# Will this change to a Trainium2 kernel pass its check?

The kernel runs 3 model parts in a row (ditl, mixerb, mamba370) on the 8 cores of one Trainium2 chip. It is written with Tile and Bass and kept as a source tree under src/, which a build step joins into one file. The check builds it, runs it in the instruction-level simulator with the race detector on, and compares the outputs with a reference. The source before the change passes.

## The change

~~~diff
--- a/src/main.py
+++ b/src/main.py
@@ -27,7 +27,7 @@
         with tc.tile_critical(name="layers", done=done):
             done.update(schedule.emit(k))
         store(nc, outs[0][256:512, :], t.y0f1)
+        store(nc, outs[1], t.y1f)
         store(nc, outs[0][0:256, :], t.y0f0)
-        store(nc, outs[1], t.y1f)
         store(nc, outs[2], t.y2f, nc.scalar)
 
--- a/src/mamba370/order.py
+++ b/src/mamba370/order.py
@@ -18,6 +18,7 @@
     conv.project(k, c, v0)
     conv.keep_on_act(k, c, put)
     decay.exponential(k, c)
+    filler(k, c)
     conv.keep_on_act(k, c, get)
     decay.softplus(k, c)
     conv.taps(k, c, put)
@@ -54,7 +55,6 @@
     decay.mask_second(k, c, 6)
     link.transposes(k, c, 2, ready)
     decay.fades(k, c, 1, 6)
-    filler(k, c)
     link.link(k, c, 0)
     link.values(k, c, 2)
     gate.tanh(k, c, 1)
--- a/src/schedule.py
+++ b/src/schedule.py
@@ -23,10 +23,10 @@
     def load(first, last, behind):
         k.sp.wait_ge(getattr(k.L, behind), LEFT)
         stream.issue(k, k.sp, bundles, first, last)
-    stream.issue(k, k.sp, bundles, dcfg.L_WMA, dcfg.L_WV)
+    stream.issue(k, k.sp, bundles, dcfg.L_WMA, dcfg.L_WMB)
     ditl_front(k, c)
     k.sp.wait_ge(k.DVE, c.ident)
-    load(dcfg.L_WV, dcfg.L_WDN, "modA")
+    load(dcfg.L_WMB, dcfg.L_WDN, "modA")
     load(dcfg.L_WDN, dcfg.END, "mix1b")
     ditl_back(k, c)
     k.sp.wait_ge(k.PE, c.mod_read)
@@ -136,6 +136,7 @@
             norm2.statistics(k, c, 0, 2)
             norm2.emit(k, c, 0, 2, 7)
             finish.prepare(k, c, 0)
+            mfold.token_rows(k, c, 1, 5)
         else:
             mlp.down(k, c, 0, 0, c.hid0, (2, 3))
             mfold.bias(k, c, 1, 5)
@@ -150,7 +151,6 @@
         if b == 0:
             mlp.up(k, c, 0, (4, 5))
             c.hid0 = c.hid
-            mfold.token_rows(k, c, 1, 2)
         else:
             mlp.down(k, c, 0, 1, c.hid0, (4, 5))
             bfold.vectors(k, c, 2)
@@ -167,6 +167,6 @@
 def while_norm_travels(k, c):
     channel_mlp.send(k, c, 1, k.t.y1f)
 def filler(k, c):
-    finish.emit(k, c, 0, 1)
+    finish.emit(k, c, 0, 5)
     finish.send(k, c, 0)
 
~~~

## Review

The diff moves filler, the L_WMB load split, token_rows and two stores. Read src/schedule.py lines 1 to 80, around its first hunk: which loads go out before and after the wait on modA?

~~~text
$ cat -n src/schedule.py | sed -n '1,80p'
1	from src.common import exchange, setup, stream, warm
2	from src.common.exchange import ARRIVED, LEFT
3	from src.common.kit import ALU, start_counts
4	from src.ditl import attention, config as dcfg, finish, mlp, modulation as mod, norm1, norm2, oproj, qkv
5	from src.mamba370 import config as bcfg, fold as bfold, order as mamba
6	from src.mixerb import channel_mlp, channel_norm, config as mcfg, fold as mfold, token_mix, token_norm
7	ARRIVALS = ["first", "modA", "modB", "mix1a", "mix1b", "mix0a", "mix0b", "h21", "h20", "rs1a", "rs1b", "rs0a", "rs0b", "y01", "y00",
8	            "th0", "th1", "c0a", "c0b", "c1a", "c1b", "xn0", "xn1", "xT", "ba", "bb", "y2"]
9	CREDITS = ["rows"]
10	GATES = ["modA", "mix1b", "h21"]
11	def all_loads(k, pid):
12	    return dcfg.loads(k, pid) + mcfg.loads(k) + bcfg.loads(k, pid)
13	def emit(k):
14	    c = start_counts(k)
15	    c.wcu, c.y0, c.turned1 = [0, 0], [0, 0], [0] * 4
16	    t = k.t
17	    static = all_loads(k, 0)
18	    k.at = stream.table([len(b) for b in static])
19	    stream.issue(k, k.act, static, 0, dcfg.ON_ACT)
20	    stream.issue(k, k.sp, static, dcfg.ON_ACT, dcfg.L_WMA)
21	    pid = k.sp.partition_id()
22	    bundles = all_loads(k, pid)
23	    def load(first, last, behind):
24	        k.sp.wait_ge(getattr(k.L, behind), LEFT)
25	        stream.issue(k, k.sp, bundles, first, last)
26	    stream.issue(k, k.sp, bundles, dcfg.L_WMA, dcfg.L_WV)
27	    ditl_front(k, c)
28	    k.sp.wait_ge(k.DVE, c.ident)
29	    load(dcfg.L_WV, dcfg.L_WDN, "modA")
30	    load(dcfg.L_WDN, dcfg.END, "mix1b")
31	    ditl_back(k, c)
32	    k.sp.wait_ge(k.PE, c.mod_read)
33	    load(mcfg.FIRST, mcfg.l_down(0), "h21")
34	    x = mixer(k, c)
35	    k.sp.wait_ge(k.X.th0, ARRIVED)
36	    stream.issue(k, k.sp, bundles, mcfg.l_down(0), mcfg.l_down(1))
37	    k.sp.wait_ge(k.X.th1, ARRIVED)
38	    stream.issue(k, k.sp, bundles, mcfg.l_down(1), len(bundles))
39	    mamba.run(k, c, x, while_norm_travels, filler)
40	    e = k.pool
41	    for n in ("first", "y01", "y00", "xn1", "y2"):
42	        e.wait_ge(getattr(k.X, n), ARRIVED)
43	    e.wait_ge(k.sent, c.sent)
44	    e.wait_ge(k.D.rows, LEFT)
45	    e.wait_ge(k.DVE, c.dve)
46	    e.wait_ge(k.ACT, c.act)
47	    e.wait_ge(k.PE, c.pe)
48	    e.nop().then_inc(k.end, 1)
49	    stored = {"y0f1": "y01", "y0f0": "y00", "y1f": "xn1", "y2f": "y2"}
50	    done = {(getattr(k.X, x), ARRIVED): [getattr(t, n)[:]] for n, x in stored.items()}
51	    done[(k.end, 1)] = [getattr(t, n)[:] for n in vars(t) if n not in stored] + [k.banks[:]]
52	    return done
53	def ditl_front(k, c):
54	    t = k.t
55	    setup.first(k, c)
56	    exchange.gather_slots(k, c, t.heard[:2], t.mhalf[:2], "first")
57	    setup.rest(k, c)
58	    mod.silu_cond(k, c)
59	    norm1.stats_on_act(k, c, 0)
60	    norm1.stats(k, c, 1)
61	    g = c.pool
62	    norm1.stats(k, c, 2)
63	    norm1.scale(k, c, 0, g - 1, k.act, ALU.add)
64	    norm1.scale(k, c, 1, g, k.act)
65	    norm1.stats(k, c, 3)
66	    mod.product(k, c, t.wmA, 2, dcfg.L_WMA, 4)
67	    at = c.pe
68	    mod.columns(k, c, dcfg.L_WMA, t.vrowA2[:], t.vcolA[:, 8:10], 5)
69	    k.dve.wait_ge(k.DVE, c.dve)
70	    mod.send(k, c, t.mineA, t.mA, t.vcolA[:, dcfg.BMA:dcfg.BMA + 2], 4, at, "modA")
71	    warm.spin(k, c, 2, 7)
72	    norm1.scale(k, c, 2, g + 1, None)
73	    norm1.scale(k, c, 3, g + 2, k.act)
74	    norm1.copy_on_dve(k, c, 2)
75	    mod.columns(k, c, dcfg.L_VB, t.vrowB[:], t.vcolB[:, 0:22], 5)
76	    c.vcolB = c.dve
77	    warm.spin(k, c, 2, 7)
78	    norm1.modulate(k, c)
79	    qkv.keys_and_queries(k, c)
80	    qkv.values(k, c, (0,))
~~~

Lines 26 to 30 show one load bundle range going out before ditl_front and the rest behind modA, then mix1b, with the wait on c.ident at line 28 between. From the hunks at 136 and 150: where do token_rows and the calls around it stand?

~~~text
$ cat -n src/schedule.py | sed -n '81,160p'
81	    attention.scores(k, c, 1)
82	    qkv.values(k, c, (1, 2, 3))
83	    attention.weigh(k, c, 1, second_modulation, qkv.copy_values)
84	    oproj.project(k, c, 1, 0, 5, (0, 1))
85	    oproj.project(k, c, 1, 1, 4, (2, 3))
86	def second_modulation(k, c):
87	    t = k.t
88	    mod.product(k, c, t.wmB, 4, dcfg.L_WMB, 0)
89	    c.mod_read = c.pe
90	    mod.columns(k, c, dcfg.L_WMB, t.vrowB2[:], t.vcolB[:, 22:26], 1)
91	    k.dve.wait_ge(k.DVE, c.dve)
92	    mod.send(k, c, t.mineB, t.mB, t.vcolB[:, dcfg.BMB:dcfg.BMB + 4], 0, c.mod_read, "modB")
93	def ditl_back(k, c):
94	    bfold.constants(k, c)
95	    oproj.own_rows(k, c, 1, 7)
96	    own = c.pe
97	    qkv.queries(k, c)
98	    mod.gathered(k, c)
99	    warm.spin(k, c, 2, 0)
100	    mod.along_rows(k, c, mod.GATE1, 1)
101	    c.rows1 = (k.ACT, c.act)
102	    oproj.prepare(k, c, 1, 7, own, c.rows1)
103	    oproj.owner(k, c, 1, 4)
104	    mod.along_rows(k, c, mod.SCALE2, 6)
105	    c.rows_norm = (k.ACT, c.act)
106	    norm2.statistics(k, c, 1, 2)
107	    norm2.emit(k, c, 1, 2, 5)
108	    attention.prepare(k, c, 0)
109	    oproj.own_rows(k, c, 0, 5)
110	    oproj.prepare(k, c, 0, 5, c.pe, c.rows1)
111	    mod.along_rows(k, c, mod.GATE2, 6)
112	    c.rows2 = (k.ACT, c.act)
113	    finish.prepare(k, c, 1)
114	    attention.transposes(k, c)
115	    warm.spin(k, c, 3, 5)
116	    mlp.up(k, c, 1, (2, 3))
117	    hid = c.hid
118	    attention.results(k, c, 0)
119	    mlp.down(k, c, 1, 0, hid, (0, 1))
120	    mlp.down(k, c, 1, 1, hid, (4, 5))
121	    mfold.columns(k, c, 6)
122	    mfold.token_rows(k, c, 0, 2)
123	    oproj.project(k, c, 0, 0, 7, (2, 3))
124	    oproj.project(k, c, 0, 1, 7, (2, 3))
125	    finish.emit(k, c, 1, 1)
126	def mixer(k, c):
127	    t = k.t
128	    x, sums, full, arrival = t.y01[:96, :], t.yss1[:96, :], t.y0f1, k.X.y01
129	    for b in mcfg.BLOCKS:
130	        token_norm.emit(k, c, b, x, sums, 3)
131	        if b == 0:
132	            finish.send(k, c, 1)
133	            mfold.bias(k, c, 0, 5)
134	            mfold.gain(k, c, 0)
135	            oproj.owner(k, c, 0, 6)
136	            norm2.statistics(k, c, 0, 2)
137	            norm2.emit(k, c, 0, 2, 7)
138	            finish.prepare(k, c, 0)
139	        else:
140	            mlp.down(k, c, 0, 0, c.hid0, (2, 3))
141	            mfold.bias(k, c, 1, 5)
142	            mfold.gain(k, c, 1)
143	        token_mix.emit(k, c, b, full, arrival, x_first=b == 1)
144	        if b == 1:
145	            exchange.await_credits(k, "rows")
146	        warm.spin(k, c, 7, 2)
147	        channel_norm.emit(k, c, b)
148	        warm.spin(k, c, 2, 2)
149	        channel_mlp.emit(k, c, b)
150	        if b == 0:
151	            mlp.up(k, c, 0, (4, 5))
152	            c.hid0 = c.hid
153	            mfold.token_rows(k, c, 1, 2)
154	        else:
155	            mlp.down(k, c, 0, 1, c.hid0, (4, 5))
156	            bfold.vectors(k, c, 2)
157	            bfold.diagonals(k, c)
158	        channel_mlp.owner(k, c, b, 3)
159	        if b == 0:
160	            k.pool.wait_ge(k.PE, c.pe)
~~~

The bounds L_WMA, L_WMB, L_WV, L_WDN in the hunk of src/schedule.py set which bundles are hoisted. This grep over src/ asks where these indices are defined, in which order they count, and which readers wait on them.

~~~text
$ grep -rnE 'L_WMB|L_WMA|L_WV\b|L_WDN|L_VB|ON_ACT|\bEND\b|wmB\b|wmA\b|\bwv\b' src
src/ditl/config.py:7:L_COND, L_X, L_WMA, L_WK, L_WQ, L_VB, L_WV, L_WMB, L_PICK, L_WO, L_WUP, L_WDN = 0, (3, 4, 1, 2), 5, 6, 7, 8, 9, 10, 11, 12, 13, 14
src/ditl/config.py:8:ON_ACT = 3
src/ditl/config.py:9:END = 15
src/ditl/config.py:25:        [(t.wmA[:], wm[:, :, bass.ds(pid * 256, 256)]), (t.vrowA2[:], rows(g("b_mod")[bass.ds(pid * 256, 256)]))],
src/ditl/config.py:29:        [(t.wv[:], chunks(g("w_v")))],
src/ditl/config.py:30:        [(t.wmB[:], wm[:, :, bass.ds(pid * 512 + 2048, 512)]), (t.vrowB2[:], rows(g("b_mod")[bass.ds(pid * 512 + 2048, 512)]))],
src/ditl/mlp.py:25:    wait(k, p, cfg.L_WDN)
src/ditl/plan.py:2:MODULATION = [("wmA", [128, 8, 256], BF16), ("wmB", [128, 8, 512], BF16)]
src/ditl/plan.py:5:    ("wv", [128, 8, 128], BF16), ("wo", [128, 1024], BF16), ("wup", [128, 8, 512], BF16), ("wdn", [128, 4, 1024], BF16),
src/ditl/qkv.py:37:        wait(k, p, cfg.L_WV)
src/ditl/qkv.py:38:        wait(k, p, cfg.L_VB)
src/ditl/qkv.py:43:            mm = p.matmul(out, lhsT=t.hT[:, kk, tt * 128:tt * 128 + 128], rhs=t.wv[:, kk, :], start=False, stop=kk == 7 and tt == 3)
src/mixerb/config.py:6:FIRST = before.END
src/mixerb/config.py:8:END = FIRST + 7
src/schedule.py:19:    stream.issue(k, k.act, static, 0, dcfg.ON_ACT)
src/schedule.py:20:    stream.issue(k, k.sp, static, dcfg.ON_ACT, dcfg.L_WMA)
src/schedule.py:26:    stream.issue(k, k.sp, bundles, dcfg.L_WMA, dcfg.L_WV)
src/schedule.py:29:    load(dcfg.L_WV, dcfg.L_WDN, "modA")
src/schedule.py:30:    load(dcfg.L_WDN, dcfg.END, "mix1b")
src/schedule.py:66:    mod.product(k, c, t.wmA, 2, dcfg.L_WMA, 4)
src/schedule.py:68:    mod.columns(k, c, dcfg.L_WMA, t.vrowA2[:], t.vcolA[:, 8:10], 5)
src/schedule.py:75:    mod.columns(k, c, dcfg.L_VB, t.vrowB[:], t.vcolB[:, 0:22], 5)
src/schedule.py:88:    mod.product(k, c, t.wmB, 4, dcfg.L_WMB, 0)
src/schedule.py:90:    mod.columns(k, c, dcfg.L_WMB, t.vrowB2[:], t.vcolB[:, 22:26], 1)
src/mamba370/config.py:8:L_VEC, L_W, L_WO = before.END, before.END + 1, before.END + 2
~~~

The change hoists bundle L_WV, index 9 in src/ditl/config.py:7, whose line 29 writes t.wv, ahead of the c.ident and modA waits. src/schedule.py has token_rows at line 153 and finish.emit at 125. Grep over src/ asks: where are the plan lists placed in memory?

~~~text
$ grep -rnE 'MODULATION|plan\.|"wv"|\bident\b|def (place|tiles|overlay|alloc)|SHARED|OVER|y0f0|BANK' src
src/ditl/plan.py:2:MODULATION = [("wmA", [128, 8, 256], BF16), ("wmB", [128, 8, 512], BF16)]
src/ditl/plan.py:5:    ("wv", [128, 8, 128], BF16), ("wo", [128, 1024], BF16), ("wup", [128, 8, 512], BF16), ("wdn", [128, 4, 1024], BF16),
src/ditl/plan.py:24:RESULT = [("y0f1", [128, 8, 256], BF16), ("y0f0", [128, 8, 256], BF16)]
src/ditl/attention.py:4:T_BANK = (4, 7)
src/ditl/attention.py:28:        p.wait_ge(*(c.bank[T_BANK[u]] if u < 2 else (k.DVE, d0 + C_AT[u - 2])))
src/ditl/attention.py:30:            mm = p.transpose(bf16(k, T_BANK[u % 2])[:, kt * 128:kt * 128 + 128], pr[:, u, kt * 128:kt * 128 + 128], t.id[:])
src/ditl/attention.py:36:        v.tensor_copy(pT[:, 0, u % 2].rearrange("p t c -> p (t c)"), bf16(k, T_BANK[u % 2], 512)).then_inc(k.DVE, 1)
src/ditl/attention.py:86:        p.wait_ge(*c.bank[T_BANK[b]])
src/ditl/attention.py:90:                mm = p.transpose(bf16(k, T_BANK[b])[:, (u % 2) * 512 + kt * 128:(u % 2) * 512 + kt * 128 + 128], k.t.pr[:, u, kt * 128:kt * 128 + 128], k.t.id[:])
src/ditl/attention.py:99:        v.tensor_copy(t.pT[:, i].rearrange("p u t c -> p (u t c)"), bf16(k, T_BANK[i])).then_inc(k.DVE, 1)
src/ditl/attention.py:101:        c.bank[T_BANK[i]] = (k.DVE, d0 + 2 * i + 1)
src/ditl/modulation.py:8:    k.pe.wait_ge(k.DVE, c.ident)
src/main.py:30:        store(nc, outs[0][0:256, :], t.y0f0)
src/schedule.py:28:    k.sp.wait_ge(k.DVE, c.ident)
src/schedule.py:49:    stored = {"y0f1": "y01", "y0f0": "y00", "y1f": "xn1", "y2f": "y2"}
src/common/warm.py:4:    k.pe.wait_ge(k.DVE, c.ident)
src/common/setup.py:22:    c.dve = c.ident = d0 + 2
src/mamba370/decay.py:10:    k.act.wait_ge(k.DVE, c.ident)
src/mamba370/order.py:32:    conv.tanh(k, c, 0, conv.BANK[put], c.tapped[put])
src/mamba370/order.py:33:    conv.tanh(k, c, 1, conv.BANK[get], c.tapped[get])
src/mamba370/order.py:34:    conv.silu(k, c, t.sT[:, put, :], 0, conv.BANK[put])
src/mamba370/order.py:35:    conv.silu(k, c, t.sT[:, get, :], 1, conv.BANK[get])
src/mamba370/order.py:47:    conv.tanh(k, c, 2, conv.BANK[v0], c.tapped[v0])
src/mamba370/order.py:48:    conv.tanh(k, c, 3, conv.BANK[v1], c.tapped[v1])
src/mamba370/order.py:49:    conv.silu(k, c, t.sT[:, v0, :], 2, conv.BANK[v0])
src/mamba370/order.py:50:    conv.silu(k, c, t.sT[:, v1, :], 3, conv.BANK[v1])
src/mamba370/gate.py:3:BANK = (7, 0)
src/mamba370/gate.py:5:    k.pe.wait_ge(*c.bank[BANK[pr]])
src/mamba370/gate.py:7:        mm = rms.matmul(k, f32(k, BANK[pr], 256), cfg.ZCOL + 128 * pr, kk)
src/mamba370/gate.py:12:    conv.tanh(k, c, 4 + pr, BANK[pr], c.gated[pr])
src/mamba370/gate.py:14:    conv.silu(k, c, k.t.gz[:, pr, :], 4 + pr, BANK[pr])
src/mamba370/conv.py:4:BANK = {ch: 1 + n for n, ch in enumerate(ORDER)}
src/mamba370/conv.py:6:    b = BANK[ch]
src/mamba370/conv.py:16:    k.act.copy(k.t.uT[:, ch, 3:259], f32(k, BANK[ch], 256)).then_inc(k.ACT, 1)
src/mamba370/conv.py:22:    k.dve.tensor_copy(k.t.uT[:, ch, 3:259], f32(k, BANK[ch], 256)).then_inc(k.DVE, 1)
src/mamba370/conv.py:26:    b = BANK[ch]
src/memory.py:6:RA = (0, dplan.MODULATION)
src/memory.py:7:RL = (0, bplan.LATE)
src/memory.py:8:RT = (6144, mplan.ROWS)
src/memory.py:9:RO = (end_of(RA), dplan.OUT)
(48 lines in all)
~~~

Lines 6 to 9 of src/memory.py start two plan lists at byte 0, one at 6144 and one at end_of(RA), and conv.BANK gives the n-th entry of ORDER, counted from 0, bank 1 plus n, but the placement of wv and y0f0 was not shown. Read src/memory.py whole: where do these lists start and which share space?

~~~text
$ cat -n src/memory.py | sed -n '1,60p'
1	from src.common import setup
2	from src.common.arena import end_of
3	from src.ditl import plan as dplan
4	from src.mamba370 import plan as bplan
5	from src.mixerb import plan as mplan
6	RA = (0, dplan.MODULATION)
7	RL = (0, bplan.LATE)
8	RT = (6144, mplan.ROWS)
9	RO = (end_of(RA), dplan.OUT)
10	RF = (RO[0], bplan.FADES)
11	R0 = (end_of(RO), setup.REGION + dplan.WEIGHTS + dplan.SMALL)
12	R1 = (end_of(R0), dplan.EARLY)
13	RM = (end_of(R0), mplan.ACTS)
14	R2 = (max(end_of(R1), end_of(RM)), dplan.of_half(1) + dplan.of_half(0))
15	R3 = (end_of(R2), dplan.RESULT + mplan.WEIGHTS + bplan.WEIGHTS)
16	RB = (R2[0], bplan.ACTS)
17	REGIONS = [RA, RL, RT, RO, RF, R0, R1, RM, R2, R3, RB]
~~~

Lines 6 to 17 of src/memory.py show RB, the mamba ACTS, starting at the same byte as R2, the per-half ditl tiles, and R0 holding setup.REGION and the ditl WEIGHTS without another base at its start. Read src/ditl/plan.py: which half tiles, RESULT and WEIGHTS entries does each list hold?

~~~text
$ cat -n src/ditl/plan.py | sed -n '1,40p'
1	from src.common.kit import BF16, F32
2	MODULATION = [("wmA", [128, 8, 256], BF16), ("wmB", [128, 8, 512], BF16)]
3	WEIGHTS = [
4	    ("wq", [128, 8, 128], BF16), ("wk", [128, 8, 128], BF16),
5	    ("wv", [128, 8, 128], BF16), ("wo", [128, 1024], BF16), ("wup", [128, 8, 512], BF16), ("wdn", [128, 4, 1024], BF16),
6	]
7	OUT = [(n + str(h), [128, 2, 1024], BF16) for h in (1, 0) for n in ("opart", "orecv")]
8	EARLY = [("x", [128, 4, 1024], BF16), ("xh", [128, 4, 1024], BF16), ("hT", [128, 8, 512], BF16)]
9	SMALL = [
10	    ("vrowA", [8, 128], BF16), ("vrowA2", [2, 128], BF16), ("vrowB", [22, 128], BF16), ("vrowB2", [4, 128], BF16), ("bv", [1, 128], BF16), ("vcolA", [128, 10], F32), ("vcolB", [128, 26], F32),
11	    ("sg", [128, 8], F32), ("sc", [128, 8], BF16), ("mineA", [128, 2], F32), ("mA", [128, 8, 2], F32), ("mineB", [128, 4], F32), ("mB", [128, 8, 4], F32),
12	    ("g1", [128, 8], F32), ("st", [128, 4, 2, 6], F32), ("mv", [128, 4, 2], F32), ("ve", [128, 4], F32), ("rs", [128, 4], F32),
13	    ("mcols", [128, 6, 8], F32), ("mhl", [128, 2, 6, 8], BF16), ("mrows", [128, 6, 256], F32), ("pick", [128, 48], BF16),
14	    ("bq8", [128, 1], F32), ("qT", [128, 512], BF16), ("kT", [128, 512], BF16), ("val", [128, 4, 128], BF16),
15	    ("pr", [128, 4, 512], BF16), ("pT", [128, 2, 2, 4, 128], BF16),
16	]
17	def of_half(h):
18	    return [(n + str(h), s, d) for n, s, d in (
19	        ("mx", [128, 4], F32), ("sm", [128, 4], F32), ("rc", [128, 4], F32), ("mix", [128, 2, 128], BF16), ("mixT", [128, 2, 128], BF16),
20	        ("xb", [128, 256], F32), ("x1", [128, 256], F32), ("xb2", [128, 256], F32), ("nss", [128, 3], F32), ("nsq", [128, 256], BF16),
21	        ("nvar", [128, 1], F32), ("nrs", [128, 1], F32), ("h2c", [128, 256], F32), ("h2n", [128, 256], BF16), ("h2T", [128, 8, 32], BF16),
22	        ("h2", [128, 8, 256], BF16), ("hid", [128, 4, 2, 128], BF16), ("part", [128, 2, 1024], BF16), ("recv", [128, 2, 1024], BF16),
23	        ("x2", [128, 256], F32), ("y0", [128, 256], BF16), ("yss", [128, 3], F32))]
24	RESULT = [("y0f1", [128, 8, 256], BF16), ("y0f0", [128, 8, 256], BF16)]
~~~

Lines 17 to 24 of src/ditl/plan.py give each half its own mix, hid, part, recv, x2, y0 and yss; wv lies in WEIGHTS of R0. RB also begins at R2. Read src/mamba370/plan.py: which tiles lie in ACTS, and what lies in LATE?

~~~text
$ cat -n src/mamba370/plan.py | sed -n '1,40p'
1	from src.common.kit import BF16, F32
2	from src.mamba370.config import WIDTH
3	WEIGHTS = [
4	    ("vrowS", [26, 128], BF16), ("vcolS", [128, 26], F32), ("wb", [128, 8, WIDTH], BF16),
5	    ("hb", [128, 3, 4], BF16), ("hbf", [128, 2, 4], F32), ("na", [128, 4], F32), ("euler", [128, 8], F32), ("skf", [128, 2], F32), ("dsk", [128, 2, 128], BF16),
6	    ("tri", [128, 256], BF16), ("uT", [128, 4, 260], BF16),
7	]
8	LATE = [("wo2", [128, 2, 1024], BF16), ("diag", [128, 4, 4, 128], BF16)]
9	FADES = [("D", [128, 4, 384], BF16), ("sg2", [128, 6, 256], F32), ("sT", [128, 4, 256], BF16), ("link", [128, 4, 384], BF16)]
10	ARRIVING = [("xT", [128, 8, 192], BF16), ("brecv", [128, 2, 1026], BF16), ("y2f", [128, 8, 256], BF16)]
11	ACTS = ARRIVING + [
12	    ("ysq1", [96, 256], BF16), ("yms", [96, 1], F32), ("yrs", [96, 1], F32), ("yxh", [96, 256], BF16), ("yxs", [128, 192], BF16),
13	    ("dT", [4, 256], F32), ("dz", [128, 2, 4], F32), ("da", [128, 2, 4], F32), ("de", [128, 2, 4], F32), ("junk2", [128, 4], F32), ("dt", [128, 2, 4], F32), ("dth", [128, 2, 4], F32), ("aa", [128, 2, 4], F32),
14	    ("ahi", [128, 2, 4], BF16), ("alo", [128, 2, 4], BF16), ("nrun", [128, 2, 4], F32), 
15	    ("Gm", [128, 384], BF16), ("vdt", [128, 2, 4, 64], BF16), ("gz", [128, 2, 256], BF16),
16	    ("yT", [128, 2, 256], BF16), ("ysq", [128, 2, 256], BF16), ("bpart", [128, 2, 1026], BF16), ("yr", [128, 256], BF16),
17	    ("bs2", [128, 4], F32), ("bro", [128, 1], F32), ("y2", [128, 256], BF16),
18	]
~~~

ARRIVING and ACTS start from R2, while LATE starts at byte 0 and, with 8192 bytes per partition, overlaps the ROWS that start at 6144. Read src/mamba370/order.py from line 1: which conv calls, bank numbers and DVE or ACT work stand around the new filler place after decay.exponential and its old place?

~~~text
$ cat -n src/mamba370/order.py | sed -n '1,75p'
1	from src.common import warm
2	from src.mamba370 import config as cfg, conv, decay, fold, gate, link, mix, out, rms
3	def run(k, c, x, travelling, filler):
4	    t = k.t
5	    c.projected, c.kept, c.tapped, c.tanh, c.gated, c.gz, c.spread, c.faded = ({} for _ in range(8))
6	    put, get, (v0, v1) = cfg.PUT, cfg.GET, cfg.VAL
7	    rms.emit(k, c, x, t.xss1[:, 1:2], 3, 4)
8	    travelling(k, c)
9	    out.residual(k, c, x)
10	    decay.logarithm(k, c)
11	    fold.weights(k, c)
12	    fold.rates(k, c)
13	    warm.spin(k, c, 12, 1)
14	    decay.columns(k, c)
15	    conv.project(k, c, put)
16	    decay.rows(k, c)
17	    conv.project(k, c, get)
18	    conv.project(k, c, v0)
19	    conv.keep_on_act(k, c, put)
20	    decay.exponential(k, c)
21	    conv.keep_on_act(k, c, get)
22	    decay.softplus(k, c)
23	    conv.taps(k, c, put)
24	    conv.taps(k, c, get)
25	    conv.project(k, c, v1)
26	    gate.project(k, c, 0)
27	    decay.running(k, c)
28	    decay.spread(k, c, 5)
29	    decay.negative(k, c)
30	    conv.keep_on_dve(k, c, v0)
31	    conv.keep_on_dve(k, c, v1)
32	    conv.tanh(k, c, 0, conv.BANK[put], c.tapped[put])
33	    conv.tanh(k, c, 1, conv.BANK[get], c.tapped[get])
34	    conv.silu(k, c, t.sT[:, put, :], 0, conv.BANK[put])
35	    conv.silu(k, c, t.sT[:, get, :], 1, conv.BANK[get])
36	    ready = c.dve
37	    gate.tanh(k, c, 0)
38	    gate.silu(k, c, 0)
39	    decay.fades(k, c, 0, 5)
40	    decay.spread(k, c, 6)
41	    conv.taps(k, c, v0)
42	    conv.taps(k, c, v1)
43	    decay.fades(k, c, 0, 6)
44	    link.product(k, c, 1, ready)
45	    link.quarter(k, c, 1)
46	    decay.mask_second(k, c, 5)
47	    conv.tanh(k, c, 2, conv.BANK[v0], c.tapped[v0])
48	    conv.tanh(k, c, 3, conv.BANK[v1], c.tapped[v1])
49	    conv.silu(k, c, t.sT[:, v0, :], 2, conv.BANK[v0])
50	    conv.silu(k, c, t.sT[:, v1, :], 3, conv.BANK[v1])
51	    ready = c.dve
52	    gate.project(k, c, 1)
53	    decay.fades(k, c, 1, 5)
54	    decay.mask_second(k, c, 6)
55	    link.transposes(k, c, 2, ready)
56	    decay.fades(k, c, 1, 6)
57	    filler(k, c)
58	    link.link(k, c, 0)
59	    link.values(k, c, 2)
60	    gate.tanh(k, c, 1)
61	    link.link(k, c, 1)
62	    gate.silu(k, c, 1)
63	    mix.mix(k, c, 0, 3)
64	    mix.mix(k, c, 1, 4)
65	    mix.gated(k, c, 0, 3, c.pe - 1)
66	    mix.gated(k, c, 1, 4, c.pe)
67	    mix.squares(k, c, 2)
68	    out.emit(k, c, (5, 6, 0, 7))
69	    warm.spin(k, c, 4, 3)
70	    out.owner(k, c, 1, 4)
~~~

Lines 15 to 31 of order.py put the new filler between decay.exponential and keep_on_act(get), with projections held undrained. Hazards now open: bank 5 reuse, token_rows overwriting rows of block 0 or wmB, L_WV's semaphore, ACTS under half 0. Read src/mixerb/fold.py: what does token_rows write, and does bias need it?

~~~text
$ cat -n src/mixerb/fold.py | sed -n '1,70p'
1	from src.common.kit import ALU, bf16, f32
2	from src.common.stream import wait
3	from src.mixerb import config as cfg
4	def columns(k, c, bank):
5	    t, d0 = k.t, c.dve
6	    wait(k, k.pe, cfg.L_VEC)
7	    k.pe.wait_ge(*c.bank[bank])
8	    k.pe.transpose(bf16(k, bank, 40), t.vrowM[:], t.id[:40, :40]).then_inc(k.PE, 1)
9	    k.dve.wait_ge(k.PE, c.pe + 1)
10	    k.dve.tensor_copy(t.vcolM[:], bf16(k, bank, 40)).then_inc(k.DVE, 1)
11	    k.dve.wait_ge(k.DVE, d0 + 1)
12	    for b in cfg.BLOCKS:
13	        at = cfg.PER_BLOCK * b + cfg.BC
14	        k.dve.tensor_copy(getattr(t, f"bcb{b}")[:], t.vcolM[:, at:at + 6]).then_inc(k.DVE, 1)
15	    c.pe, c.dve = c.pe + 1, d0 + 3
16	    c.vcolM = d0 + 3
17	    c.bank[bank] = (k.DVE, d0 + 1)
18	def token_rows(k, c, b, bank):
19	    t, p = k.t, k.pe
20	    wait(k, p, cfg.L_VEC)
21	    p.wait_ge(*c.bank[bank])
22	    for n in range(2):
23	        for q in range(3):
24	            mm = p.matmul(k.banks[32 * q:32 * q + 32, bank, n * 256:n * 256 + 256], lhsT=t.ones[0:1, 0:32], rhs=t.trow[:, 2 * b + n, q * 256:q * 256 + 256], start=True, stop=True)
25	    mm.then_inc(k.PE, 1)
26	    c.pe += 1
27	    k.act.wait_ge(k.PE, c.pe)
28	    k.act.copy(t.tgb[:, 2 * b:2 * b + 2, :].rearrange("p n c -> p (n c)"), f32(k, bank, 512, 96)).then_inc(k.ACT, 1)
29	    c.act = c.tgb = c.act + 1
30	    c.bank[bank] = (k.ACT, c.act)
31	def bias(k, c, b, bank):
32	    t, p, v = k.t, k.pe, k.dve
33	    w, bcb, col = getattr(t, f"wcu{b}"), getattr(t, f"bcb{b}"), cfg.PER_BLOCK * b
34	    wait(k, p, cfg.l_up(b))
35	    p.wait_ge(k.DVE, c.vcolM)
36	    p.wait_ge(*c.bank[bank])
37	    for m in range(3):
38	        for kk in range(6):
39	            mm = p.matmul(f32(k, bank)[:, m:m + 1], lhsT=w[:, kk, m * 128:m * 128 + 128], rhs=bcb[:, kk:kk + 1], start=kk == 0, stop=kk == 5)
40	    mm.then_inc(k.PE, 1)
41	    c.pe = c.raw = c.pe + 1
42	    v.wait_ge(k.PE, c.pe)
43	    v.tensor_tensor(getattr(t, f"bupf{b}")[:], f32(k, bank, 3), t.vcolM[:, col + cfg.BUP:col + cfg.BUP + 3], ALU.add).then_inc(k.DVE, 1)
44	    c.dve += 1
45	    c.bank[bank] = (k.DVE, c.dve)
46	def gain(k, c, b):
47	    t, v = k.t, k.dve
48	    w, col = getattr(t, f"wcu{b}"), cfg.PER_BLOCK * b + cfg.GC
49	    v.wait_ge(k.PE, c.raw)
50	    for kk in range(6):
51	        v.tensor_scalar(w[:, kk, :], w[:, kk, :], t.vcolM[:, col + kk:col + kk + 1], None, ALU.mult).then_inc(k.DVE, 1)
52	    c.dve += 6
53	    c.wcu[b] = c.dve
~~~

Lines 18 to 30 of src/mixerb/fold.py answer that token_rows writes t.tgb slots 2b to 2b+1, so block 1 does not touch block 0, and it waits on and sets c.bank; bias does not read tgb. Next the filler, from its diff line: does decay.py hold bank 5 across that place?

~~~text
$ cat -n src/mamba370/decay.py | sed -n '1,75p'
1	from src.common import exchange
2	from src.common.kit import ACT, ALU, f32
3	from src.mamba370 import config as cfg
4	from src.mamba370.rms import chunk
5	def flat(a):
6	    return a[:].rearrange("p i h -> p (i h)")
7	def both(a):
8	    return a.unsqueeze(1).to_broadcast([128, 2, 4])
9	def logarithm(k, c):
10	    k.act.wait_ge(k.DVE, c.ident)
11	    k.act.activation(k.t.junk2[:], k.t.one[:, 0:4], ACT.Ln).then_inc(k.ACT, 1)
12	    c.act += 1
13	def columns(k, c):
14	    t, p = k.t, k.pe
15	    p.wait_ge(k.X.xT, exchange.ARRIVED)
16	    p.wait_ge(k.DVE, c.wb)
17	    p.wait_ge(*c.bank[0])
18	    for kk in range(6):
19	        mm = p.matmul(f32(k, 0, 256, 4).rearrange("p (i r a) -> p i r a", i=2, r=8), lhsT=t.wb[:, kk, cfg.DTCOL:cfg.WIDTH], rhs=chunk(k, kk), start=kk == 0, stop=kk == 5)
20	    mm.then_inc(k.PE, 1)
21	    c.pe += 1
22	    k.dve.wait_ge(k.PE, c.pe)
23	    k.dve.tensor_copy(t.dT[:], f32(k, 0, 256, 4)).then_inc(k.DVE, 1)
24	    c.dve = c.dT = c.dve + 1
25	    c.bank[0] = (k.DVE, c.dve)
26	def rows(k, c):
27	    k.pe.wait_ge(k.DVE, c.dT)
28	    k.pe.wait_ge(*c.bank[7])
29	    for i in range(2):
30	        mm = k.pe.matmul(f32(k, 7)[:, 4 * i:4 * i + 4], lhsT=k.t.dT[:, 128 * i:128 * i + 128], rhs=k.t.id32[:4, :4], start=True, stop=True)
31	    mm.then_inc(k.PE, 1)
32	    c.pe = c.dt_rows = c.pe + 1
33	def exponential(k, c):
34	    t, v, d0 = k.t, k.dve, c.dve
35	    v.wait_ge(k.PE, c.dt_rows)
36	    v.tensor_tensor(t.dz[:], f32(k, 7, 8).rearrange("p (i h) -> p i h", i=2), both(t.hbf[:, 0, :]), ALU.add).then_inc(k.DVE, 1)
37	    v.wait_ge(k.DVE, d0 + 1)
38	    v.scalar_tensor_tensor(flat(t.da), flat(t.dz), -1.0, flat(t.dz), ALU.mult, ALU.min).then_inc(k.DVE, 1)
39	    k.pool.wait_ge(k.DVE, d0 + 2)
40	    k.pool.tensor_tensor(flat(t.de), t.euler[:], flat(t.da), ALU.pow).then_inc(k.POOL, 1)
41	    c.pool, c.dve = c.pool + 1, d0 + 2
42	    c.dt_exp = c.pool
43	    c.bank[7] = (k.DVE, d0 + 1)
44	def softplus(k, c):
45	    t, v, d0 = k.t, k.dve, c.dve
46	    k.act.wait_ge(k.POOL, c.dt_exp)
47	    k.act.activation(t.da[:], t.de[:], ACT.Ln, bias=1.0).then_inc(k.ACT, 1)
48	    c.act += 1
49	    v.wait_ge(k.ACT, c.act)
50	    v.scalar_tensor_tensor(flat(t.dt), flat(t.dz), 0.0, flat(t.da), ALU.max, ALU.add).then_inc(k.DVE, 1)
51	    v.wait_ge(k.DVE, d0 + 1)
52	    v.tensor_tensor(t.aa[:], t.dt[:], both(t.na[:]), ALU.mult).then_inc(k.DVE, 1)
53	    v.tensor_scalar(t.dth[:], t.dt[:], 0.5, None, ALU.mult).then_inc(k.DVE, 1)
54	    v.wait_ge(k.DVE, d0 + 2)
55	    v.tensor_copy(t.ahi[:], t.aa[:]).then_inc(k.DVE, 1)
56	    v.wait_ge(k.DVE, d0 + 4)
57	    v.tensor_tensor(t.alo[:], t.aa[:], t.ahi[:], ALU.subtract).then_inc(k.DVE, 1)
58	    c.dve = c.alo = d0 + 5
59	def running(k, c):
60	    t, p = k.t, k.pe
61	    p.wait_ge(k.DVE, c.alo)
62	    p.wait_ge(k.POOL, c.tri)
63	    p.wait_ge(*c.bank[0])
64	    for n, a in enumerate((t.ahi, t.alo)):
65	        p.matmul(f32(k, 0)[:, 0:4], lhsT=t.tri[:, 0:128], rhs=a[:, 0, :], start=n == 0, stop=n == 1)
66	    for n, a in enumerate((t.ahi, t.alo)):
67	        p.matmul(f32(k, 0)[:, 4:8], lhsT=t.tri[:, 128:256], rhs=a[:, 0, :], start=n == 0, stop=False)
68	        mm = p.matmul(f32(k, 0)[:, 4:8], lhsT=t.tri[:, 0:128], rhs=a[:, 1, :], start=False, stop=n == 1)
69	    mm.then_inc(k.PE, 1)
70	    c.pe = c.ran = c.pe + 1
71	def negative(k, c):
72	    k.dve.wait_ge(k.PE, c.ran)
73	    k.dve.tensor_scalar(flat(k.t.nrun), f32(k, 0, 8), -1.0, None, ALU.mult).then_inc(k.DVE, 1)
74	    c.dve = c.nrun = c.dve + 1
75	    c.bank[0] = (k.DVE, c.dve)
~~~

decay.py lines 13 to 43 use banks 0 and 7 in columns, rows and exponential and save their counts by name; bank 5 does not occur there before spread's argument. Following the filler's call in src/schedule.py, read src/ditl/finish.py: what do emit and send read, write, wait on and count?

~~~text
$ cat -n src/ditl/finish.py | sed -n '1,60p'
1	from src.common import exchange, ownersum
2	from src.common.kit import ALU, f32
3	from src.ditl.modulation import GATE2, GATE2_BIAS
4	def prepare(k, c, half):
5	    t, v = k.t, k.dve
6	    v.wait_ge(k.DVE, c.dve)
7	    v.wait_ge(*c.rows2)
8	    v.tensor_tensor(getattr(t, f"xb2{half}")[:], getattr(t, f"x1{half}")[:], t.mrows[:, GATE2_BIAS, :], ALU.add).then_inc(k.DVE, 1)
9	    c.dve = c.xb2 = c.dve + 1
10	def emit(k, c, half, bank):
11	    t, v, d0 = k.t, k.dve, c.dve
12	    g = lambda n: getattr(t, n + str(half))
13	    ownersum.emit(k, c, g("recv"), [getattr(k.X, f"rs{half}{s}") for s in "ab"], exchange.ARRIVED, 4, bank)
14	    v.wait_ge(k.PE, c.pe)
15	    v.tensor_tensor(g("x2")[:], f32(k, bank, 256), t.mrows[:, GATE2, :], ALU.mult).then_inc(k.DVE, 1)
16	    v.wait_ge(k.DVE, d0 + 1)
17	    v.scalar_tensor_tensor(g("y0")[:], g("x2")[:], 1.0, g("xb2")[:], ALU.mult, ALU.add, accum_out=g("yss")[:, 0:1]).then_inc(k.DVE, 1)
18	    c.dve = c.y0[half] = d0 + 2
19	    c.bank[bank] = (k.DVE, d0 + 1)
20	def send(k, c, half):
21	    k.pool.wait_ge(k.DVE, c.y0[half])
22	    exchange.spread_rows(k, c, getattr(k.t, f"y0f{half}")[:], getattr(k.t, f"y0{half}")[:], f"y0{half}")
~~~

finish.py lines 10 to 22 read recv0, xb20 and mrows, write x20 and y00, and update c.bank by the DVE. One hazard remains from the diff's hoist: does L_WV share a semaphore with an earlier bundle so that a wait can be met by either? Read src/common/stream.py, imported at src/schedule.py:1: issue, wait and table.

~~~text
$ cat -n src/common/stream.py | sed -n '1,60p'
1	RING = 14
2	def open_ring(k):
3	    return [k.tc.alloc_semaphore(f"ld{i}") for i in range(RING)]
4	def table(sizes):
5	    total, out = [0] * RING, []
6	    for n, m in enumerate(sizes):
7	        total[n % RING] += 16 * m
8	        out.append((n % RING, total[n % RING]))
9	    return out
10	def issue(k, queue, bundles, first, last):
11	    for n in range(first, last):
12	        slot, value = k.at[n]
13	        mine = 16 * len(bundles[n])
14	        if value > mine:
15	            queue.wait_ge(k.ld[slot], value - mine)
16	        for dst, src in bundles[n]:
17	            queue.dma_start(out=dst, in_=src).then_inc(k.ld[slot], 16)
18	def wait(k, engine, n):
19	    slot, value = k.at[n]
20	    engine.wait_ge(k.ld[slot], value)
~~~

stream.py lines 1 to 14 answer that the ring has 14 slots, so L_WV, index 9, takes slot 9 with no earlier bundle and needs no ring wait. Still open: bodies of token_mix, exchange, spread, link and ownersum, the place of tgb, and store. Does the changed kernel pass?

## Verdict

1. The change issues L_WV before ditl_front, moves token_rows(1) ahead of token_mix of block 0 on bank 5, moves filler ahead of keep_on_act(get) on bank 5, and stores y1f before y0f0.
2. L_WV: formerly behind c.ident and modA (schedule.py:28-29). Its index is 9 and RING is 14 (stream.py:1-14), so slot 9 has no earlier bundle. wv lies in R0, whose base is end_of(RO); R1 and RM start at end_of(R0) (memory.py:11-13). The end of RT was not read and stays open.
3. token_rows: block 1 writes tgb slots 2 and 3, waits on c.bank, updates c.bank and c.tgb (fold.py:18-30). bias(0, 5) before it records its DVE drain of bank 5 (fold.py:42-45). The place of tgb and the body of token_mix were not read; open, likely harmless.
4. Filler bank: conv uses 1 plus n (conv.py:4), columns and rows use 0 and 7 (decay.py:17-30), and finish.emit records its drain (finish.py:19). ownersum and spread were not read; open.
5. Filler data: it reads recv0, xb20 and mrows. exponential waits on d0 + 1 and d0 + 2 for dz and da, and saves c.dt_exp for de (decay.py:37-42). Earlier reading of half 0 precedes more of the ACTS writes.
6. The weightiest risk is a wait of the filler on rs0a and rs0b. mlp.down stands earlier (schedule.py:140, 155), so a cycle is unlikely.
7. The stores are likely ordered by the done table (schedule.py:49-50). Likely result: passes.

Forecast: passes.

## The check

~~~text
tile_stack_ditl_mixerb_mamba370.py: 39 modules, 1766 lines
Relative error of output 0 in the simulator: 2.356e-03
Relative error of output 1 in the simulator: 5.168e-03
Relative error of output 2 in the simulator: 6.840e-03
1 passed
~~~

## What the pass rests on

The check passed; the outputs agree within 0.7 percent. The hoisted token_rows(1), now ahead of token_mix of block 0, writes slots of t.tgb that differ per block (src/mixerb/fold.py:28); the reader of tgb was not printed. Where in src/ are tgb and c.tgb read, and where is tgb placed?

~~~text
$ grep -rnE 'tgb|trow\b' src
src/mixerb/config.py:24:        vec += [(t.trow[:, 2 * b, :], row(g("g_t"))), (t.trow[:, 2 * b + 1, :], row(g("b_t")))]
src/mixerb/plan.py:8:WEIGHTS = of_block(0) + of_block(1) + [("vrowM", [40, 128], BF16), ("vcolM", [128, 40], F32), ("tgb", [96, 4, 256], BF16)]
src/mixerb/plan.py:9:ROWS = [("trow", [1, 4, 768], BF16)]
src/mixerb/fold.py:24:            mm = p.matmul(k.banks[32 * q:32 * q + 32, bank, n * 256:n * 256 + 256], lhsT=t.ones[0:1, 0:32], rhs=t.trow[:, 2 * b + n, q * 256:q * 256 + 256], start=True, stop=True)
src/mixerb/fold.py:28:    k.act.copy(t.tgb[:, 2 * b:2 * b + 2, :].rearrange("p n c -> p (n c)"), f32(k, bank, 512, 96)).then_inc(k.ACT, 1)
src/mixerb/fold.py:29:    c.act = c.tgb = c.act + 1
src/mixerb/token_norm.py:7:    k.dve.wait_ge(k.ACT, c.tgb)
src/mixerb/token_norm.py:8:    ownernorm.scaled(k, c, x, g("trs")[:], t.tgb[:, 2 * b, :], t.tgb[:, 2 * b + 1, :], t.tmid[:], t.th[:], bank)
~~~

token_norm.py lines 7 to 8 read slots 2b and 2b+1 of tgb, for block 0 ahead of the moved token_rows and for block 1 after it, so the two blocks have separate slots. The change also turned the filler's bank from 1 to 5. How does conv.py project, drain and record the banks 1 to 4 held around the new place?

~~~text
$ cat -n src/mamba370/conv.py | sed -n '1,62p'
1	from src.common.kit import ACT, ALU, f32
2	from src.mamba370 import config as cfg, rms
3	ORDER = (cfg.PUT, cfg.GET, 0, 1)
4	BANK = {ch: 1 + n for n, ch in enumerate(ORDER)}
5	def project(k, c, ch):
6	    b = BANK[ch]
7	    k.pe.wait_ge(*c.bank[b])
8	    for kk in range(6):
9	        mm = rms.matmul(k, f32(k, b, 256), ch * 128, kk)
10	    mm.then_inc(k.PE, 1)
11	    c.pe += 1
12	    c.projected[ch] = c.pe
13	def keep_on_act(k, c, ch):
14	    k.act.wait_ge(k.PE, c.projected[ch])
15	    k.act.wait_ge(k.POOL, c.tri)
16	    k.act.copy(k.t.uT[:, ch, 3:259], f32(k, BANK[ch], 256)).then_inc(k.ACT, 1)
17	    c.act += 1
18	    c.kept[ch] = (k.ACT, c.act)
19	def keep_on_dve(k, c, ch):
20	    k.dve.wait_ge(k.PE, c.projected[ch])
21	    k.dve.wait_ge(k.POOL, c.tri)
22	    k.dve.tensor_copy(k.t.uT[:, ch, 3:259], f32(k, BANK[ch], 256)).then_inc(k.DVE, 1)
23	    c.dve += 1
24	    c.kept[ch] = (k.DVE, c.dve)
25	def taps(k, c, ch):
26	    b = BANK[ch]
27	    k.pe.wait_ge(*c.kept[ch])
28	    k.pe.wait_ge(k.DVE, c.diag)
29	    for j in range(4):
30	        mm = k.pe.matmul(f32(k, b, 256), lhsT=k.t.diag[:, ch, j, :], rhs=k.t.uT[:, ch, j:j + 256], start=j == 0, stop=j == 3)
31	    mm.then_inc(k.PE, 1)
32	    c.pe += 1
33	    c.tapped[ch] = c.pe
34	def tanh(k, c, slot, bank, at):
35	    k.act.wait_ge(k.PE, at)
36	    k.act.activation(k.t.sg2[:, slot, :], f32(k, bank, 256), ACT.Tanh, scale=0.5).then_inc(k.ACT, 1)
37	    c.act += 1
38	    c.tanh[slot] = c.act
39	def silu(k, c, out, slot, bank):
40	    k.dve.wait_ge(k.ACT, c.tanh[slot])
41	    k.dve.scalar_tensor_tensor(out, k.t.sg2[:, slot, :], 1.0, f32(k, bank, 256), ALU.add, ALU.mult).then_inc(k.DVE, 1)
42	    c.dve += 1
43	    c.bank[bank] = (k.DVE, c.dve)
~~~

conv.py lines 5 to 12 answer that project records c.projected but not c.bank, so c.bank does not protect a held projection; lines 19 to 22 drain channel 0 from bank 3 by the DVE. At the new place that bank is held until order.py's keep_on_dve. Does filler on bank 3 spoil the outputs?

The moved filler is safe because it was also given bank 5. At its new place the projection of channel 0, likely v0, sits in bank 3 until keep_on_dve, and project sets no c.bank entry. On bank 3 the PE would write the owner sum over it, with c.bank[3] still naming an older reader. The DVE waits for that matmul, reads it, and later copies the same bank to uT, so the order is complete and no race is likely; the values of output 2 should be wrong.

~~~diff
--- a/src/schedule.py
+++ b/src/schedule.py
@@ -167,6 +167,6 @@
 def while_norm_travels(k, c):
     channel_mlp.send(k, c, 1, k.t.y1f)
 def filler(k, c):
-    finish.emit(k, c, 0, 5)
+    finish.emit(k, c, 0, 3)
     finish.send(k, c, 0)
 
~~~

Wrong values: output 2 should exceed its tolerance because uT of channel 0 likely holds the owner sum instead of its projection; outputs 0 and 1 should stay correct, and no race or deadlock should be reported.

~~~text
tile_stack_ditl_mixerb_mamba370.py: 39 modules, 1766 lines
Relative error of output 0 in the simulator: 2.356e-03
Relative error of output 1 in the simulator: 5.168e-03
Relative error of output 2 in the simulator: 3.565e-01
E   AssertionError: relative error 3.565298e-01 > 2e-2 in output 2
E   assert 0.35652975310160373 < 0.02
1 failed
~~~

## Why

At its new place the filler passes on bank 5, which src/mamba370/conv.py does not use. There, project leaves its result in one of banks 1 to 4 and records c.projected but not c.bank, so a wait on c.bank does not protect a result not yet copied to uT. The run with bank 3 at the same place bears this out: output 2 failed with relative error 0.357, outputs 0 and 1 kept their errors, and no race was reported. The runs do not isolate the earlier L_WV load, the moved token_rows or the swapped stores. In these versions the filler held on bank 1 at its old place, after conv.silu on that bank, and on bank 5 before keep_on_act(get), and failed there on bank 3, still awaiting keep_on_dve.

Read before the verdict: src/schedule.py:1-80, src/schedule.py:81-160, src/memory.py:1-60, src/ditl/plan.py:1-40, src/mamba370/plan.py:1-40, src/mamba370/order.py:1-75, src/mixerb/fold.py:1-70, src/mamba370/decay.py:1-75, src/ditl/finish.py:1-60, src/common/stream.py:1-60.
